# Will this change to a Trainium2 kernel pass its check?

The kernel runs 3 model parts in a row (ditl, santa, persimmon) on the 8 cores of one Trainium2 chip. It is written with Tile and Bass and kept as a source tree under src/, which a build step joins into one file. The check builds it, runs it in the instruction-level simulator with the race detector on, and compares the outputs with a reference. The source before the change passes.

## The change

~~~diff
--- a/src/santa/layer.py
+++ b/src/santa/layer.py
@@ -44,44 +44,25 @@
     weights.up(env, (2, 3))
     at = {name: env.pack_b.at[name][0] for name in env.pack_b.at}
     env.b_up, gains = at["b_up"], (at["g_m"], at["b_m"])
-    landing = [getattr(m, f"zo0{n}")[:] for n in range(4)] + [m.h2s1[:], m.h2s0[:], env.y0_all[:, :, :]]
-    with tc.collective(replica_groups=ALL, shared_outs=landing, sems=5) as cc:
-        rest, one, two = out.Products(env, m, 0, (1, 3, 6, 7)), ln.Second(env, m, 1, c.power3), ln.Second(env, m, 0, c.power4)
-        out.products(env, rest, 3, 1)
+    env.gains = gains
+    env.rest, one = out.Products(env, m, 0, (1, 3, 6, 7)), ln.Second(env, m, 1, c.power3)
+    with tc.collective(replica_groups=ALL, shared_outs=[m.h2s1[:]], sems=1) as cc:
+        out.products(env, env.rest, 3, 1)
         out.sums(env, m, 1, 0, x, 0)
-        out.products(env, rest, 3, 1)
+        out.products(env, env.rest, 3, 1)
         with section(env, "b_ln2", 0) as s:
             out.add(env, m, s, 1, 1, x)
             one.spread(s)
             turns = iter((2, 2, 2, 0))
-            one.level(s, lambda: rest.run(s, next(turns), dve=False))
+            one.level(s, lambda: env.rest.run(s, next(turns), dve=False))
             env.nc.tensor.wait_ge(s.dve.sem, s.dve.n)
             one.turn(s, gains)
-        exchange.gather(cc, 2, m.h2s1[:], m.h21[:], "R p k i -> S p R k i")
-        for i in range(4):
-            give(cc, 0, m, 0, i)
-        env.stream.behind(m.h21)
-        weights.down(env)
-        persimmon.coefficients(env)
-        persimmon.turn_keys(env, range(12), 0)
-        out.add_bias(env, m, 1)
-        ffn.up(env, m, 1, 0, env.b_up)
-        env.stream.pause()
-        ffn.up(env, m, 1, 1, env.b_up)
-        env.stream.pause()
-        out.sums(env, m, 0, 0, x, 0)
-        ditl.finish(env, cc, 4)
-        with section(env, "b_ln2b", 1) as s:
-            out.add(env, m, s, 0, 1, x)
-            two.spread(s)
-        ffn.up(env, m, 1, 2, env.b_up, two.level)
-        env.stream.pause()
-        with section(env, "b_ln2c", 1) as s:
-            two.turn(s, gains)
-        exchange.gather(cc, 3, m.h2s0[:], m.h20[:], "R p k i -> S p R k i")
-        ffn.up(env, m, 1, 3, env.b_up)
-        env.stream.pause()
-        out.add_bias(env, m, 0)
+        exchange.gather(cc, 0, m.h2s1[:], m.h21[:], "R p k i -> S p R k i")
+    env.stream.behind(m.h21)
+    weights.down(env)
+    persimmon.coefficients(env)
+    persimmon.turn_keys(env, range(12), 0)
+    out.add_bias(env, m, 1)
 def down(env, cc, slot, g, nb, between=None, then=None):
     m = env.santa
     part = ffn.down(env, m, g, nb, between)
@@ -97,19 +78,40 @@
     with exchange.on_core_0(env):
         env.nc.sync.dma_start(out=env.outs[1][384 * g : 384 * g + 384, cols].rearrange("(r i) f -> r i f", i=48), in_=env.y1[g][nb])
 def block_1(env):
-    tc, m, stream = env.tc, env.santa, env.stream
-    landing = [m.z0[:], m.z1[:], m.z2[:], m.z3[:], env.y1[1][0:2]]
+    tc, m, stream, x, two = env.tc, env.santa, env.stream, env.ditl.y, ln.Second(env, env.santa, 0, env.consts.power4)
+    landing = [getattr(m, f"zo0{n}")[:] for n in range(4)] + [m.h2s0[:], env.y0_all[:, :, :], m.z0[:], m.z1[:]]
     with tc.collective(replica_groups=ALL, shared_outs=landing, sems=6) as cc:
+        for i in range(4):
+            give(cc, 0, m, 0, i)
+        ffn.up(env, m, 1, 0, env.b_up)
+        stream.pause()
+        ffn.up(env, m, 1, 1, env.b_up)
+        stream.pause()
+        ditl.finish(env, cc, 3)
+        ffn.up(env, m, 1, 2, env.b_up, lambda s: out.add(env, m, s, 0, 0, x))
+        stream.pause()
+        with section(env, "b_ln2b", 1) as s:
+            out.add(env, m, s, 0, 1, x)
+            two.spread(s)
+        ffn.up(env, m, 1, 3, env.b_up, two.level)
+        stream.pause()
+        with section(env, "b_ln2c", 0) as s:
+            two.turn(s, env.gains)
+        exchange.gather(cc, 2, m.h2s0[:], m.h20[:], "R p k i -> S p R k i")
+        out.add_bias(env, m, 0)
         ditl.store(env, (0,))
-        for nb in range(4):
-            down(env, cc, nb, 1, nb)
+        down(env, cc, 4, 1, 0)
+        stream.pause()
+        ditl.store(env, (2,))
+        down(env, cc, 5, 1, 1)
+        stream.pause()
+        persimmon.load_projection(env, 0)
+    with tc.collective(replica_groups=ALL, shared_outs=[m.z2[:], m.z3[:], env.y1[1][0:2]], sems=4) as cc:
+        for nb in (2, 3):
+            down(env, cc, nb - 2, 1, nb)
             stream.pause()
-            if nb == 0:
-                ditl.store(env, (2,))
-            else:
-                persimmon.load_projection(env, nb - 1)
-            if nb > 1:
-                add_up(env, cc, 2 + nb, 1, nb - 2, nb % 2)
+            persimmon.load_projection(env, nb - 1)
+            add_up(env, cc, nb, 1, nb - 2, nb % 2)
 def block_0(env):
     tc, m, c, stream = env.tc, env.santa, env.persimmon, env.stream
     with tc.collective(replica_groups=ALL, shared_outs=[c.hs[:], c.xr[:], env.y1[1][2:4], m.z0[:], m.z1[:]], sems=6) as cc:
~~~

## Review

The diff moves the h2s0 work, the give calls and ditl.finish from the collective of five semaphores that the diff shows ahead of down in src/santa/layer.py into block_1, with new slots and semaphore counts. This look at lines 1 to 80 of the file asks which slots, tiles and helpers that collective uses and in which order.

~~~text
$ cat -n src/santa/layer.py | sed -n '1,80p'
1	from src.common import exchange, warm
2	from src.common.section import section
3	from src.common.types import ALL
4	from src.ditl import layer as ditl
5	from src.persimmon import layer as persimmon
6	from src.persimmon import weights as persimmon_weights
7	from src.santa import attention, ffn, fold, ln, out, plan, qkv, weights
8	def load(env):
9	    env.santa = env.arena.table("b", plan.TABLE)
10	    env.pack_b = fold.load(env, env.santa)
11	    out.build(env, env.santa)
12	def early(env):
13	    nc, m = env.nc, env.santa
14	    env.pack_b.turn(nc, env.arena.bank(3), env.consts.ident)
15	    fold.bias(env, m)
16	    weights.out(env)
17	def give(cc, slot, m, g, i):
18	    nb = out.ORDER[i]
19	    zs = [getattr(m, f"zo{g}{n}")[:] for n in out.ORDER[i - 1 : i + 1]] if i % 2 else None
20	    exchange.scatter(cc, slot + i // 2, getattr(m, f"zo{g}{nb}")[:], getattr(m, f"po{g}{nb}")[:], "R (S i) t f -> S (R i) t f", i=16, wait=i % 2 == 1, acquire=zs)
21	def attention_half(env):
22	    tc, m, x, c = env.tc, env.santa, env.ditl.y, env.consts
23	    landing = [m.xs0[:], m.xs1[:], m.kvs[:]] + [getattr(m, f"zo1{n}")[:] for n in range(4)]
24	    with tc.collective(replica_groups=ALL, shared_outs=landing, sems=5) as cc:
25	        warm.up(env, 2, 7)
26	        ln.first(env, m, x)
27	        exchange.gather(cc, 0, m.xs1[:], m.xt[:, 1], "R p k i -> S p R k i")
28	        env.pack_b.out(env.nc, m.cols[:], "b_q", "b_m")
29	        fold.bias_out(env, m)
30	        qkv.keys_values(env, m)
31	        exchange.gather(cc, 1, m.kvs[:], m.kv[:], "R p k t -> S p R k t")
32	        exchange.gather(cc, 2, m.xs0[:], m.xt[:, 0], "R p k i -> S p R k i")
33	        out.load(env, m)
34	        persimmon.load(env)
35	        env.stream.behind(m.xt, m.kv)
36	        persimmon_weights.keys(env)
37	        weights.up(env, (0, 1))
38	        warm.up(env, 24, 3)
39	        qkv.later(env, m)
40	        attention.run(env, m, out.Products(env, m, 1, (1, 3)))
41	        for i in range(4):
42	            give(cc, 3, m, 1, i)
43	    env.stream.behind(*(getattr(m, f"po1{n}") for n in range(4)))
44	    weights.up(env, (2, 3))
45	    at = {name: env.pack_b.at[name][0] for name in env.pack_b.at}
46	    env.b_up, gains = at["b_up"], (at["g_m"], at["b_m"])
47	    landing = [getattr(m, f"zo0{n}")[:] for n in range(4)] + [m.h2s1[:], m.h2s0[:], env.y0_all[:, :, :]]
48	    with tc.collective(replica_groups=ALL, shared_outs=landing, sems=5) as cc:
49	        rest, one, two = out.Products(env, m, 0, (1, 3, 6, 7)), ln.Second(env, m, 1, c.power3), ln.Second(env, m, 0, c.power4)
50	        out.products(env, rest, 3, 1)
51	        out.sums(env, m, 1, 0, x, 0)
52	        out.products(env, rest, 3, 1)
53	        with section(env, "b_ln2", 0) as s:
54	            out.add(env, m, s, 1, 1, x)
55	            one.spread(s)
56	            turns = iter((2, 2, 2, 0))
57	            one.level(s, lambda: rest.run(s, next(turns), dve=False))
58	            env.nc.tensor.wait_ge(s.dve.sem, s.dve.n)
59	            one.turn(s, gains)
60	        exchange.gather(cc, 2, m.h2s1[:], m.h21[:], "R p k i -> S p R k i")
61	        for i in range(4):
62	            give(cc, 0, m, 0, i)
63	        env.stream.behind(m.h21)
64	        weights.down(env)
65	        persimmon.coefficients(env)
66	        persimmon.turn_keys(env, range(12), 0)
67	        out.add_bias(env, m, 1)
68	        ffn.up(env, m, 1, 0, env.b_up)
69	        env.stream.pause()
70	        ffn.up(env, m, 1, 1, env.b_up)
71	        env.stream.pause()
72	        out.sums(env, m, 0, 0, x, 0)
73	        ditl.finish(env, cc, 4)
74	        with section(env, "b_ln2b", 1) as s:
75	            out.add(env, m, s, 0, 1, x)
76	            two.spread(s)
77	        ffn.up(env, m, 1, 2, env.b_up, two.level)
78	        env.stream.pause()
79	        with section(env, "b_ln2c", 1) as s:
80	            two.turn(s, gains)
~~~

Lines 47 to 80 and the removed lines of the diff show the old order: slots 0 and 1 for give, 2 and 3 for the gathers, 4 for ditl.finish, and out.sums before ditl.finish as a call of its own. The lines printed stop before down and block_1. This look at lines 80 to 150 of src/santa/layer.py asks how many slots each block claims.

~~~text
$ cat -n src/santa/layer.py | sed -n '80,150p'
80	            two.turn(s, gains)
81	        exchange.gather(cc, 3, m.h2s0[:], m.h20[:], "R p k i -> S p R k i")
82	        ffn.up(env, m, 1, 3, env.b_up)
83	        env.stream.pause()
84	        out.add_bias(env, m, 0)
85	def down(env, cc, slot, g, nb, between=None, then=None):
86	    m = env.santa
87	    part = ffn.down(env, m, g, nb, between)
88	    if then:
89	        then(env)
90	    exchange.scatter(cc, slot, getattr(m, f"z{nb}")[:], part[:], "R (S i) t f -> S (R i) t f", i=16)
91	def add_up(env, cc, slot, g, nb, which, b=None):
92	    m, dst = env.santa, env.y1[g][nb]
93	    y = ffn.add_up(env, m, g, nb, which, 4 + nb % 2 if b is None else b, env.persimmon.work if g else None)
94	    exchange.to_core_0(env, cc, slot, [dst[r] for r in range(8)], y, dst)
95	def store(env, g, nb):
96	    cols = slice(nb * 512, (nb + 1) * 512)
97	    with exchange.on_core_0(env):
98	        env.nc.sync.dma_start(out=env.outs[1][384 * g : 384 * g + 384, cols].rearrange("(r i) f -> r i f", i=48), in_=env.y1[g][nb])
99	def block_1(env):
100	    tc, m, stream = env.tc, env.santa, env.stream
101	    landing = [m.z0[:], m.z1[:], m.z2[:], m.z3[:], env.y1[1][0:2]]
102	    with tc.collective(replica_groups=ALL, shared_outs=landing, sems=6) as cc:
103	        ditl.store(env, (0,))
104	        for nb in range(4):
105	            down(env, cc, nb, 1, nb)
106	            stream.pause()
107	            if nb == 0:
108	                ditl.store(env, (2,))
109	            else:
110	                persimmon.load_projection(env, nb - 1)
111	            if nb > 1:
112	                add_up(env, cc, 2 + nb, 1, nb - 2, nb % 2)
113	def block_0(env):
114	    tc, m, c, stream = env.tc, env.santa, env.persimmon, env.stream
115	    with tc.collective(replica_groups=ALL, shared_outs=[c.hs[:], c.xr[:], env.y1[1][2:4], m.z0[:], m.z1[:]], sems=6) as cc:
116	        ffn.up(env, m, 0, 0, env.b_up)
117	        stream.pause()
118	        ditl.store(env, (1, 3))
119	        add_up(env, cc, 1, 1, 2, 1, 6)
120	        ffn.up(env, m, 0, 1, env.b_up)
121	        stream.pause()
122	        persimmon.load_values(env, (0,))
123	        add_up(env, cc, 2, 1, 3, 0, 7)
124	        ffn.up(env, m, 0, 2, env.b_up, persimmon.level(env))
125	        stream.pause()
126	        persimmon.norm(env)
127	        persimmon.share(env, cc, 0, 5)
128	        ffn.up(env, m, 0, 3, env.b_up)
129	        stream.pause()
130	        down(env, cc, 3, 0, 0, persimmon.project(env), persimmon.rotate)
131	        stream.pause()
132	        store(env, 1, 0)
133	        persimmon.load_values(env, (1, 2))
134	        down(env, cc, 4, 0, 1, persimmon.score(env))
135	        stream.pause()
136	        persimmon.load_output(env)
137	        store(env, 1, 1)
138	        store(env, 1, 2)
139	        persimmon.maxima(env)
140	    with tc.collective(replica_groups=ALL, shared_outs=[c.mixes[:], c.ys[:], m.z2[:], m.z3[:], env.y1[0][:, :, :, :]], sems=8) as cc:
141	        down(env, cc, 2, 0, 2, persimmon.exponents(env))
142	        stream.pause()
143	        store(env, 1, 3)
144	        add_up(env, cc, 4, 0, 0, 1)
145	        store(env, 0, 0)
146	        down(env, cc, 3, 0, 3, persimmon.weigh(env))
147	        stream.pause()
148	        persimmon.weigh_rest(env)
149	        persimmon.mix(env, cc, 0)
150	        add_up(env, cc, 5, 0, 1, 0)
~~~

Lines 85 to 112 show that down takes one slot, so the new 0, 1, 2, 3, 4 and 5 are distinct unless ditl.finish uses more than one. The new lambda hands out.add to ffn.up inside its section. From the calls to ffn.up and ffn.down at lines 68 and 87, this look asks when ffn.up invokes its callback and which banks it uses at that time.

~~~text
$ cat -n src/santa/ffn.py | sed -n '1,70p'
1	from src.common.groups import Groups
2	from src.common.section import section
3	from src.common.types import ACT, ADD
4	from src.santa import config as cfg
5	def gelu(env, m, s, g, n, bank, bias):
6	    out = getattr(m, f"hid{g}{n // 2}")[:, n % 2, :].rearrange("p (t s i) -> p s t i", t=3, s=8)
7	    return env.nc.scalar.activation(out, bank[:, 0:384].rearrange("p (s t i) -> p s t i", s=8, t=3), ACT.Gelu_apprx_tanh, bias=m.cols[:, bias + n : bias + n + 1])
8	def up(env, m, g, part, bias, between=None):
9	    nc, a, h2s = env.nc, env.arena, (m.h2s0, m.h2s1)[g]
10	    ws = [env.stream.get(f"b_up{j}") for j in range(4)]
11	    with section(env, f"b_up{g}{part}", part % 2) as s:
12	        groups = Groups(env, s, (4, 5))
13	        for n in (2 * part, 2 * part + 1):
14	            def matmuls(bank):
15	                for k in range(cfg.KT):
16	                    last = nc.tensor.matmul(bank[:, 0:384], ws[k // 4][:, k % 4, n * 128 : (n + 1) * 128], h2s[:, :, k, :], start=k == 0, stop=k == cfg.KT - 1)
17	                return last
18	            groups.run(matmuls, (nc.scalar, s.act, lambda bank: [gelu(env, m, s, g, n, bank, bias)]))
19	            s.free(s.act, a.psum[4 + n % 2])
20	            if between and n % 2 == 0:
21	                between(s)
22	        if g == 0 and part == 3:
23	            nc.scalar.preload_act_table(ACT.Exp)
24	        env.stream.go(nc.tensor)
25	        s.free(s.pe, h2s, *ws)
26	        s.free(s.act, getattr(m, f"hid{g}{part}"), m.cols)
27	def down(env, m, g, nb, between=None):
28	    nc, a, hids = env.nc, env.arena, [getattr(m, f"hid{g}{i}") for i in range(4)]
29	    part = getattr(m, f"part{g}{nb % (4, 3)[g]}")
30	    ws = [env.stream.get(f"b_down{j}") for j in range(4)]
31	    with section(env, f"b_down{g}{nb}", nb % 2) as s:
32	        groups = Groups(env, s, (6, 7) if nb % 2 == 0 else (7, 6))
33	        for t in range(3):
34	            def matmuls(bank):
35	                for k in range(cfg.HID):
36	                    last = nc.tensor.matmul(bank, hids[k // 2][:, k % 2, t * 128 : (t + 1) * 128], ws[k // 2][:, k % 2, nb * 512 : (nb + 1) * 512], start=k == 0, stop=k == cfg.HID - 1)
37	                return last
38	            groups.run(matmuls, (nc.scalar, s.act, lambda bank: [nc.scalar.copy(part[:, t, :], bank)]))
39	            if between:
40	                between(s, t)
41	            s.free(s.act, a.psum[groups.banks[t % 2]])
42	        env.stream.go(nc.tensor)
43	        s.free(s.pe, *hids, *ws)
44	        s.free(s.act, part)
45	    return part
46	def add_up(env, m, g, nb, which, b, stats=None):
47	    nc, a, fold, rows = env.nc, env.arena, env.consts.fold, slice(64 * (nb // 2), 64 * (nb // 2) + 48)
48	    z, ps, cols = getattr(m, f"z{nb}"), env.arena.bank(b), slice(nb % 2 * 512, nb % 2 * 512 + 512)
49	    y, x1 = (m.ya, m.yb)[nb % 2], (m.x10, m.x11)[g]
50	    with section(env, f"b_sum{g}{nb}", which) as s:
51	        for t in range(3):
52	            last = nc.tensor.matmul(ps[rows], fold[:, t, :], z[:, t, :], start=t == 0, stop=t == 2)
53	        if g == 0 and nb == 3:
54	            env.stream.go(nc.tensor)
55	        nc.vector.wait_ge(s.pe.sem, s.pe.up(last))
56	        n = s.dve.up(nc.vector.tensor_tensor(out=y[rows], in0=ps[rows], in1=x1[rows, cols], op=ADD))
57	        s.free(s.dve, *a.banks(b))
58	        if stats is not None:
59	            nc.vector.wait_ge(s.dve.sem, n)
60	            s.dve.up(nc.vector.bn_stats(out=stats[rows, 6 * (nb % 2) : 6 * (nb % 2) + 6], in_=y[rows]))
61	            s.free(s.dve, stats)
62	        s.free(s.pe, z, fold)
63	        s.free(s.dve, y, x1)
64	    return y[rows]
~~~

The changed lines replace out.sums of group 0 by out.add inside the section of ffn.up, and still use out.add_bias. From the calls at lines 51, 54, 72 and 75, this look asks which banks and tiles out.sums, out.add and out.add_bias use, and on which engines and with which waits.

~~~text
$ cat -n src/santa/out.py | sed -n '1,80p'
1	from src.common import bias
2	from src.common.section import section
3	from src.common.types import ADD
4	ORDER = (0, 2, 1, 3)
5	def load(env, m):
6	    halves = [env.ins[name][h : h + 1024] for name in ("santa_b_o", "santa_b_down") for h in (0, 1024)]
7	    bias.load(env.nc.sync, m.brow, halves)
8	def build(env, m):
9	    nc, c = env.nc, env.consts
10	    for lo in (0, 64):
11	        rows = slice(lo, lo + 64)
12	        wide = lambda t: t[rows, rows].unsqueeze(1).broadcast_to([64, 2, 64])
13	        nc.vector.tensor_scalar_mul(m.pairs32[rows].rearrange("p (b f) -> p b f", b=2), wide(c.ident32), 0.5)
14	        nc.vector.tensor_copy(m.pairs16[rows].rearrange("p (b f) -> p b f", b=2), wide(c.ident))
15	class Products:
16	    def __init__(self, env, m, g, banks):
17	        self.env, self.m, self.g, self.banks, self.at, self.busy = env, m, g, banks, 0, {}
18	    def run(self, s, n, dve=True):
19	        nc, m, g, w, mix = self.env.nc, self.m, self.g, self.env.stream.get("b_o"), (self.m.mix0, self.m.mix1)[self.g]
20	        for _ in range(n):
21	            nb, j, b = ORDER[self.at // 3], self.at % 3, self.banks[self.at % len(self.banks)]
22	            count, value, before = self.busy.get(b, (None, 0, None))
23	            if before is s:
24	                nc.tensor.wait_ge(count.sem, value)
25	            bank, part = self.env.arena.bank(b), getattr(m, f"po{g}{nb}")
26	            for h in range(2):
27	                last = nc.tensor.matmul(bank, mix[:, h, 128 * j : 128 * j + 128], w[:, h, 512 * nb : 512 * nb + 512], start=h == 0, stop=h == 1)
28	            eng, count, copy = ((nc.scalar, s.act, nc.scalar.copy), (nc.vector, s.dve, nc.vector.tensor_copy))[self.at % 2 and dve]
29	            eng.wait_ge(s.pe.sem, s.pe.up(last))
30	            self.busy[b] = (count, count.up(copy(part[:, j, :], bank)), s)
31	            s.free(count, part, self.env.arena.psum[b])
32	            self.at += 1
33	        s.free(s.pe, mix, w)
34	def products(env, p, n, which):
35	    with section(env, "b_out", which) as s:
36	        p.run(s, n)
37	def add(env, m, s, g, pair, x):
38	    nc, c, b = env.nc, env.consts, 4 + 2 * (1 - g) + pair
39	    ps, own, cols = env.arena.bank(b), slice(64 * g, 64 * g + 64), slice(512 * pair, 512 * pair + 512)
40	    nc.tensor.matmul(ps, m.pairs16[own], x[own, cols], start=True, stop=False, skip_group_check=True)
41	    halves = [(h, slice(64 * h, 64 * h + 48)) for h in range(2)]
42	    for h, rows in halves:
43	        nc.tensor.matmul(ps[rows], c.ones[32 * h : 32 * h + 1, 0:48], m.brow[32 * h : 32 * h + 1, cols], start=False, stop=False, skip_group_check=True)
44	    zs = [getattr(m, f"zo{g}{pair + 2 * h}") for h in range(2)]
45	    for t in range(3):
46	        for h, rows in halves:
47	            last = nc.tensor.matmul(ps[rows], c.fold[:, t, :], zs[h][:, t, :], start=False, stop=t == 2, skip_group_check=True)
48	    nc.vector.wait_ge(s.pe.sem, s.pe.up(last))
49	    n = s.dve.up(nc.vector.bn_stats(out=work(m, g)[:, 6 * pair : 6 * pair + 6], in_=ps))
50	    nc.scalar.wait_ge(s.dve.sem, n)
51	    x1 = (m.x10, m.x11)[g]
52	    s.act.up(nc.scalar.copy(x1[:, cols], ps))
53	    s.free(s.pe, m.pairs16, x, m.brow, c.ones, c.fold, *zs)
54	    s.free(s.dve, m.work)
55	    s.free(s.act, x1, *env.arena.banks(b))
56	def work(m, g):
57	    return m.work[:, 32 * g : 32 * g + 32]
58	def sums(env, m, g, pair, x, which):
59	    with section(env, "b_x1", which) as s:
60	        add(env, m, s, g, pair, x)
61	def add_bias(env, m, g):
62	    nc, a, c, x1 = env.nc, env.arena, env.consts, (m.x10, m.x11)[g]
63	    with section(env, "b_bd", 0) as s:
64	        for pair in range(2):
65	            b, cols = 6 + pair, slice(512 * pair, 512 * pair + 512)
66	            for h in range(2):
67	                p = slice(64 + 32 * h, 65 + 32 * h)
68	                last = nc.tensor.matmul(a.bank(b)[64 * h : 64 * h + 64], c.ones[p, 0:64], m.brow[p, cols], start=True, stop=True)
69	            nc.vector.wait_ge(s.pe.sem, s.pe.up(last))
70	            s.dve.up(nc.vector.tensor_tensor(out=x1[:, cols], in0=a.bank(b), in1=x1[:, cols], op=ADD))
71	            s.free(s.dve, *a.banks(b))
72	        s.free(s.pe, m.brow, c.ones)
73	        s.free(s.dve, x1)
~~~

Lines 38 to 55 of src/santa/out.py put the group 0 pair 0 sum in bank 6, apart from banks 4 and 5 of ffn.up, and lines 20 and 21 of src/santa/ffn.py call the callback once per part. Open are the section parities in the new order and the bodies of the helpers. From the import at line 2, this grep asks how src/common/section.py handles which and the semaphores.

~~~text
$ grep -rnE . src/common/section.py
1:from contextlib import contextmanager
2:ENGINES = ("pe", "act", "dve", "pool", "sp")
3:class Count:
4:    def __init__(self, sem):
5:        self.sem, self.n = sem, 0
6:    def up(self, inst, by=1):
7:        inst.then_inc(self.sem, by)
8:        self.n += by
9:        return self.n
10:class Section:
11:    def __init__(self, sems, done):
12:        self.done = done
13:        for name, sem in zip(ENGINES, sems):
14:            setattr(self, name, Count(sem))
15:    def free(self, count, *tensors, at=None):
16:        self.done.setdefault((count.sem, count.n if at is None else at), []).extend(t[:] for t in tensors)
17:@contextmanager
18:def section(env, name, which=0):
19:    done = {}
20:    s = Section(env.sems[which], done)
21:    with env.tc.tile_critical(name=name, done=done):
22:        yield s
23:        for e in ENGINES:
24:            c = getattr(s, e)
25:            if c.n:
26:                done.setdefault((c.sem, c.n), [])
~~~

Lines 20 and 60 of src/santa/layer.py show a scatter and a gather call; the change moves the give calls of group 0, on slots 0 and 1 as before, into a collective of six semaphores, and puts the gather of line 60 on slot 0 of a collective of one. From these calls and the import at line 1, this look at src/common/exchange.py asks which semaphores, waits and acquires the scatter, gather and to_core_0 helpers use, and which tiles they name.

~~~text
$ cat -n src/common/exchange.py | sed -n '1,60p'
1	from contextlib import contextmanager
2	from concourse import mybir
3	from concourse.replica_groups import get_cc_xor_peer_info
4	from src.common.types import CORES
5	class Due:
6	    total = {}
7	def _land(cc, slot, inc, wait, acquire, sources=()):
8	    key = (id(cc), slot)
9	    Due.total[key] = Due.total.get(key, 0) + inc
10	    if wait:
11	        cc.wait_inc(cc.sems[slot], Due.total.pop(key), acquire=acquire if isinstance(acquire, list) else [acquire], acquire_for_writing=list(sources))
12	def gather(cc, slot, dst, src, pattern, wait=True, acquire=None):
13	    inc = cc.remote_dma_broadcast_einops(dst, src, remote_sem=cc.sems[slot], repeat=pattern)
14	    _land(cc, slot, inc, wait, dst if acquire is None else acquire)
15	def scatter(cc, slot, dst, src, pattern, wait=True, acquire=None, **sizes):
16	    inc = cc.remote_dma_broadcast_einops(dst, src, remote_sem=cc.sems[slot], rearrange=pattern, sizes=sizes or None)
17	    _land(cc, slot, inc, wait, dst if acquire is None else acquire)
18	def to_core_0(env, cc, slot, dst, src, whole):
19	    for arm in env.tc.SwitchCoreId([mybir.EngineType.Pool], n=128):
20	        rank = arm.logical % CORES
21	        peers = [get_cc_xor_peer_info(arm.logical - rank + r, r, node_id_4=arm.node_id_4) for r in range(CORES)]
22	        to = peers[rank]
23	        cc.remote_dma(dst[rank], src, remote_sem=cc.sems[slot], pid=to.peer_pid, routing_id=to.peer_routing_id, dma_engine_mask=to.peer_dma_mask)
24	        if rank == 0:
25	            cc.wait_inc(cc.sems[slot], sum(p.peer_dma_mask.bit_count() for p in peers), acquire=[whole])
26	def from_core_7(env, cc, slot, dst, src):
27	    for arm in env.tc.SwitchCoreId([mybir.EngineType.Pool], n=128):
28	        rank = arm.logical % CORES
29	        peers = [get_cc_xor_peer_info(arm.logical - rank + 7, 7 ^ r, node_id_4=arm.node_id_4) for r in range(CORES)]
30	        for r, to in enumerate(peers if rank == 7 else ()):
31	            cc.remote_dma(dst, src(r), remote_sem=cc.sems[slot], pid=to.peer_pid, routing_id=to.peer_routing_id, dma_engine_mask=to.peer_dma_mask)
32	        cc.wait_inc(cc.sems[slot], peers[rank].peer_dma_mask.bit_count(), acquire=[dst])
33	@contextmanager
34	def on_core_0(env):
35	    with env.tc.If(env.pid == 0):
36	        yield
~~~

Lines 5 to 17 of src/common/exchange.py show one total per collective and slot, so give twice on slot 0 and twice on slot 1 are closed by the waits of odd i. Open: z0 and z1 now land in the same collective as the zo0 tiles, h2s0 and y0_all. From m.z0 and zo0 in the diff and TABLE at line 9, this grep asks where they lie.

~~~text
$ grep -rnE . src/santa/plan.py
1:from src.common.types import BF16, F32, KB
2:A = 4 * KB
3:T = A + 196 * KB
4:SLOTS = [A + (100 + 8 * i) * KB for i in range(12)]
5:TABLE = {
6:    "wf": ([128, 8, 512], BF16, A + 44 * KB),
7:    "ga": ([128, 2, 2, 8], BF16, A + 58 * KB + 512),
8:    "ga32": ([128, 2, 2, 8], F32, A + 58 * KB + 576),
9:    "fold": ([128, 2, 256], F32, A + 59 * KB),
10:    "rows": ([44, 128], BF16, A + 96 * KB),
11:    "cols": ([128, 44], F32, T + 6688),
12:    "bias": ([128, 4], F32, T + 6880),
13:    "work": ([128, 64], F32, A + 8 * KB),
14:    "brow": ([128, 1024], BF16, A),
15:    "xn": ([128, 1024], BF16, A + 6 * KB),
16:    "xt": ([128, 2, 8, 48], BF16, A + 40 * KB),
17:    "xs0": ([128, 8, 8, 48], BF16, A + 12 * KB),
18:    "xs1": ([128, 8, 8, 48], BF16, A + 18 * KB),
19:    "kv": ([128, 2, 96], BF16, A + 42 * KB),
20:    "kvs": ([128, 8, 2, 96], BF16, A + 64 * KB),
21:    "q": ([128, 2, 768], BF16, A + 28 * KB),
22:    "kt": ([128, 768], BF16, A + 31 * KB),
23:    "vt": ([128, 768], BF16, A + 32 * KB + 512),
24:    "v": ([128, 6, 128], BF16, A + 34 * KB),
25:    "p": ([128, 3, 768], BF16, A + 18 * KB),
26:    "pt": ([128, 2, 768], BF16, A + 24 * KB),
27:    "mixq": ([128, 2, 128], BF16, A + 52 * KB),
28:    "nm": ([128, 12], F32, A + 52 * KB + 512),
29:    "sums": ([128, 12], F32, A + 52 * KB + 576),
30:    "rec": ([128, 12], F32, A + 52 * KB + 640),
31:    "mix0": ([128, 2, 384], BF16, A + 3 * KB + 512),
32:    "mix1": ([128, 2, 384], BF16, A + 2 * KB),
33:    "pairs32": ([128, 128], F32, A + 27 * KB),
34:    "pairs16": ([128, 128], BF16, A + 27 * KB + 512),
35:    **{f"po1{i}": ([128, 3, 512], BF16, SLOTS[5 + i // 2] + i % 2 * 3 * KB) for i in range(4)},
36:    **{f"po0{i}": ([128, 3, 512], BF16, A + (18, 21, 28, 31)[i] * KB) for i in range(4)},
37:    **{f"zo{g}{i}": ([128, 3, 512], BF16, SLOTS[8 + 2 * g + i // 2] + i % 2 * 3 * KB) for g in range(2) for i in range(4)},
38:    "x11": ([128, 1024], F32, A + 12 * KB),
39:    "x10": ([128, 1024], F32, A + 16 * KB),
40:    "xn21": ([128, 1024], BF16, A + 36 * KB),
(52 lines in all)
~~~

A second open point is ditl.finish, which the new order runs before out.add of pair 0, with slot 3. From ditl.finish and y0_all in the diff, this grep over src asks where finish, y0_all and the tile env.ditl.y are set, written and read.

~~~text
$ grep -rnE 'def finish|y0_all|ditl\.y\b|def store|def arena|class Arena|def table' src
src/ditl/layer.py:73:def finish(env, cc, slot):
src/ditl/layer.py:75:    exchange.to_core_0(env, cc, slot, [env.y0_all[r] for r in range(8)], m.y[:], env.y0_all[:, :, :])
src/ditl/layer.py:76:def store(env, parts):
src/ditl/layer.py:81:            env.nc.sync.dma_start(out=rows.rearrange("i r f -> r i f"), in_=env.y0_all[:, p : p + n, :])
src/common/arena.py:4:class Arena:
src/common/arena.py:18:    def table(self, layer, rows):
src/common/env.py:8:        self.y0_all = self.nc.dram_tensor("y0_all", [8, 128, 1024], BF16)
src/santa/layer.py:22:    tc, m, x, c = env.tc, env.santa, env.ditl.y, env.consts
src/santa/layer.py:47:    landing = [getattr(m, f"zo0{n}")[:] for n in range(4)] + [m.h2s1[:], m.h2s0[:], env.y0_all[:, :, :]]
src/santa/layer.py:95:def store(env, g, nb):
src/santa/attention.py:51:    def finish(self, i):
src/persimmon/layer.py:59:def finish(env):
src/persimmon/values.py:30:def finish(env, m):
~~~

Lines 31 to 40 of src/santa/plan.py give mix0, pairs16, the po0 and the zo0 tiles, but the output stops before z0, h2s0 and the hid and part tiles. The grep over src found finish at line 73 of src/ditl/layer.py and y0_all as DRAM at src/common/env.py line 8. This look at the end of the table asks where z0, z1, h20, h2s0 and part10 lie.

~~~text
$ cat -n src/santa/plan.py | sed -n '36,60p'
36	    **{f"po0{i}": ([128, 3, 512], BF16, A + (18, 21, 28, 31)[i] * KB) for i in range(4)},
37	    **{f"zo{g}{i}": ([128, 3, 512], BF16, SLOTS[8 + 2 * g + i // 2] + i % 2 * 3 * KB) for g in range(2) for i in range(4)},
38	    "x11": ([128, 1024], F32, A + 12 * KB),
39	    "x10": ([128, 1024], F32, A + 16 * KB),
40	    "xn21": ([128, 1024], BF16, A + 36 * KB),
41	    "xn20": ([128, 1024], BF16, A + 2 * KB),
42	    "h21": ([128, 16, 48], BF16, A + 24 * KB),
43	    "h20": ([128, 16, 48], BF16, A + 25 * KB + 512),
44	    "h2s1": ([128, 8, 16, 48], BF16, A + 40 * KB),
45	    "h2s0": ([128, 8, 16, 48], BF16, A + 52 * KB),
46	    **{f"hid{g}{i}": ([128, 2, 384], BF16, A + (28 + 6 * g) * KB + 1536 * i) for g in range(2) for i in range(4)},
47	    **{f"part1{i}": ([128, 3, 512], BF16, A + (20, 23, 0)[i] * KB) for i in range(3)},
48	    **{f"part0{i}": ([128, 3, 512], BF16, A + (52 + 3 * i) * KB) for i in range(4)},
49	    **{f"z{i}": ([128, 3, 512], BF16, A + (64 + 3 * i) * KB) for i in range(4)},
50	    "ya": ([128, 512], BF16, A + 5 * KB),
51	    "yb": ([128, 512], BF16, A + 6 * KB),
52	}
~~~

Lines 44 to 49 of src/santa/plan.py put z0 and z1 at A+64 to A+70 KB and h2s0 at A+52 to A+64 KB; line 37 puts zo0 in SLOTS[8] and SLOTS[9]. The hazard: weights.down and the keys now come before zo0 is claimed. From weights.down in the diff and SLOTS at line 4, this grep asks which slots the weight tiles claim.

~~~text
$ grep -rnE 'SLOTS|stream\.(load|put|add|start|take|behind|queue|ask|at)\b|A \+ \(?(6[0-9]|7[0-9]|16[0-9]|17[0-9])\b|\("b_(up|down|o)|b_down' src
src/ditl/layer.py:21:    bias.load(nc.sync, m.brow, [env.ins[name][:] for name in ("ditl_b_o", "ditl_b_down")])
src/ditl/layer.py:47:        env.stream.behind(m.xt)
src/ditl/layer.py:65:    env.stream.behind(m.mix0, m.mix1)
src/ditl/plan.py:30:    "brow": ([128, 1024], BF16, A + 76 * KB),
src/ditl/plan.py:40:    "mixes": ([128, 8, 2, 64], BF16, A + 60 * KB),
src/ditl/plan.py:41:    "h2": ([128, 8, 128], BF16, A + 62 * KB),
src/ditl/plan.py:42:    "gate0": ([128, 1024], F32, A + 68 * KB),
src/ditl/plan.py:43:    "gate1": ([128, 1024], F32, A + 72 * KB),
src/ditl/weights.py:4:    env.stream.load(f"a_mod{part}", [128, cols.stop - cols.start], lambda t: [(t[:], env.ins["ditl_w_mod"][:, cols])], slot=(0, 6)[part])
src/ditl/weights.py:7:        env.stream.load(f"a_{name}{j}", [128, 4, 1024], lambda t, j=j: [(t[:], tiled(env.ins[f"ditl_w_{name}"], 4 * j, 4))], slot=slots[j])
src/ditl/weights.py:9:    env.stream.load("a_qkv", [128, 3, 8, 128], lambda t: [(t[:, i], env.ins[f"ditl_w_{n}"].rearrange("(p k) c -> p k c", k=8)) for i, n in enumerate("qkv")], slot=2)
src/ditl/weights.py:15:        env.stream.load(f"a_up{j}", [128, 8, 512], lambda t, part=part: [(t[:], tiled(env.ins["ditl_w_up"], 0, 8, part))], slot=(10, 11, 0, 1, 2, 3, 4, 5)[j])
src/common/stream.py:3:SLOTS = 12
src/common/stream.py:9:        self.sems = [env.tc.alloc_semaphore(f"slot{i}") for i in range(SLOTS + 3)]
src/common/stream.py:27:        at = RING + slot * SLOT if slot < SLOTS else CACHE + (slot - SLOTS) * SLOT
src/santa/layer.py:35:        env.stream.behind(m.xt, m.kv)
src/santa/layer.py:43:    env.stream.behind(*(getattr(m, f"po1{n}") for n in range(4)))
src/santa/layer.py:63:        env.stream.behind(m.h21)
src/santa/plan.py:4:SLOTS = [A + (100 + 8 * i) * KB for i in range(12)]
src/santa/plan.py:20:    "kvs": ([128, 8, 2, 96], BF16, A + 64 * KB),
src/santa/plan.py:35:    **{f"po1{i}": ([128, 3, 512], BF16, SLOTS[5 + i // 2] + i % 2 * 3 * KB) for i in range(4)},
src/santa/plan.py:37:    **{f"zo{g}{i}": ([128, 3, 512], BF16, SLOTS[8 + 2 * g + i // 2] + i % 2 * 3 * KB) for g in range(2) for i in range(4)},
src/santa/plan.py:49:    **{f"z{i}": ([128, 3, 512], BF16, A + (64 + 3 * i) * KB) for i in range(4)},
src/santa/weights.py:3:    ins, load, shape = env.ins, env.stream.load, dict(p=128, k=8)
src/santa/weights.py:7:    env.stream.load("b_o", [128, 2, 2048], lambda t: [(t[:], tiled(env.ins["santa_w_o"], 0, 2))], slot=7)
src/santa/weights.py:10:        env.stream.load(f"b_up{j}", [128, 4, 1024], lambda t, j=j: [(t[:], tiled(env.ins["santa_w_up"], 4 * j, 4))], slot=j)
src/santa/weights.py:13:        env.stream.load(f"b_down{j}", [128, 2, 2048], lambda t, j=j: [(t[:], tiled(env.ins["santa_w_down"], 2 * j, 2))], slot=4 + j)
src/santa/ffn.py:30:    ws = [env.stream.get(f"b_down{j}") for j in range(4)]
src/santa/ffn.py:31:    with section(env, f"b_down{g}{nb}", nb % 2) as s:
src/santa/out.py:6:    halves = [env.ins[name][h : h + 1024] for name in ("santa_b_o", "santa_b_down") for h in (0, 1024)]
src/santa/out.py:19:        nc, m, g, w, mix = self.env.nc, self.m, self.g, self.env.stream.get("b_o"), (self.m.mix0, self.m.mix1)[self.g]
src/persimmon/weights.py:4:        env.stream.load(f"c_k{j}", [128, 8, 512], lambda t, j=j: [(t[:], w[:, 8 * j : 8 * j + 8, :])], slot=12 + j)
src/persimmon/weights.py:8:        env.stream.load(f"c_v{j}", [128, 8, 512], lambda t, j=j: [(t[:], w[:, 8 * j : 8 * j + 8, :])], slot=8 + j)
src/persimmon/weights.py:11:    env.stream.load(f"c_w{n}", [128, 16, 256], lambda t: [(t[:], env.ins[f"persimmon_w_{n}"].rearrange("(p k) c -> p k c", k=16))], slot=9 + i)
src/persimmon/weights.py:13:    env.stream.load("c_o", [128, 16, 256], lambda t: [(t[:], env.ins["persimmon_w_o"].rearrange("(k p) c -> p k c", p=128))], slot=11)
~~~

Lines 7 to 13 of src/santa/weights.py put b_down in slots 4 to 7, apart from zo0 in SLOTS[8] and SLOTS[9], so that claim closes. Now persimmon.coefficients and turn_keys run before give reads po00 to po03 at A+18 to A+34 KB. From those diff calls, this grep asks which persimmon tiles lie there and what both functions write.

~~~text
$ grep -rnE ': \(\[.*A \+ \(?[123]?[0-9]\b|^[A-Z]+ = |turn_keys|coefficients|def (turn|load)|\.kt|wide|coef' src/persimmon
src/persimmon/config.py:2:EPS = 1e-5
src/persimmon/config.py:3:SCALE = 0.125
src/persimmon/config.py:4:KT = D // 128
src/persimmon/config.py:5:ROPE = 16
src/persimmon/layer.py:4:def load(env):
src/persimmon/layer.py:7:def coefficients(env):
src/persimmon/layer.py:10:    prepare.coefficients(env, env.persimmon)
src/persimmon/layer.py:12:def turn_keys(env, ns, which):
src/persimmon/layer.py:14:def load_projection(env, i):
src/persimmon/layer.py:16:def load_values(env, js):
src/persimmon/layer.py:18:def load_output(env):
src/persimmon/plan.py:2:A = 4 * KB
src/persimmon/plan.py:3:T = A + 196 * KB
src/persimmon/plan.py:4:TABLE = {
src/persimmon/plan.py:5:    "xn": ([128, 1024], BF16, A + 34 * KB),
src/persimmon/plan.py:6:    "h": ([128, 16, 48], BF16, A + 38 * KB),
src/persimmon/plan.py:10:    "qd": ([48, 4, 2, 64], BF16, A + 3 * KB),
src/persimmon/plan.py:11:    "v": ([48, 4, 64], BF16, A + 39 * KB + 512),
src/persimmon/plan.py:12:    "rot": ([48, 2, 4, 64], F32, A + 26 * KB),
src/persimmon/plan.py:13:    "t2": ([48, 2, 4, 64], F32, A + 10 * KB),
src/persimmon/plan.py:18:    "vp": ([64, 192], F32, A + 34 * KB),
src/persimmon/plan.py:19:    "mixes": ([128, 8, 2, 48], BF16, A + 36 * KB + 512),
src/persimmon/plan.py:29:    "e9": ([128, 24, 9], F32, A + 34 * KB + 768),
src/persimmon/plan.py:30:    "small": ([128, 4, 32], F32, A + 35 * KB + 608),
src/persimmon/plan.py:31:    "mix": ([128, 2, 48], BF16, A + 9 * KB + 256),
src/persimmon/plan.py:32:    "gb": ([128, 2, 16], BF16, A + 9 * KB + 448),
src/persimmon/plan.py:33:    "gains": ([48, 2, 64], BF16, A + 9 * KB + 512),
src/persimmon/plan.py:34:    "angle": ([48, 2, 16], BF16, A + 9 * KB + 768),
src/persimmon/plan.py:36:    "sf": ([48, 2, 32], F32, A + 8 * KB + 512),
src/persimmon/plan.py:37:    "work": ([128, 32], F32, A + 8 * KB + 768),
src/persimmon/plan.py:39:    "ss": ([48, 24], F32, A + 9 * KB),
src/persimmon/ln.py:21:        wide = lambda i: m.gb[:, i, :].unsqueeze(2).broadcast_to([128, 16, 48])
src/persimmon/ln.py:23:        n = s.dve.up(nc.vector.tensor_tensor(out=t, in0=ps.rearrange("p (k t) -> p k t", k=16), in1=wide(0), op=MUL))
src/persimmon/ln.py:25:        s.dve.up(nc.vector.tensor_tensor(out=m.h[:], in0=t, in1=wide(1), op=ADD))
src/persimmon/prepare.py:4:def load(env, m):
src/persimmon/prepare.py:15:def coefficients(env, m):
src/persimmon/rotate.py:7:    coef = lambda t, w: t[:].unsqueeze(2).broadcast_to([48, 2, 4, w])
src/persimmon/rotate.py:17:        s.dve.up(tt(out=rot, in0=v, in1=coef(m.cf, 64), op=MUL))
src/persimmon/rotate.py:18:        s.dve.up(tt(out=t2[:, :, :, 0:n], in0=v[:, :, :, n : 2 * n], in1=coef(m.sf, 2 * n)[:, :, :, 0:n], op=MUL))
src/persimmon/rotate.py:19:        dve(s, tt(out=t2[:, :, :, n : 2 * n], in0=v[:, :, :, 0:n], in1=coef(m.sf, 2 * n)[:, :, :, n : 2 * n], op=MUL))
(45 lines in all)
~~~

The printed lines of src/persimmon, cut at 40 of 45, list one tile between A+18 and A+34 KB, rot, at src/persimmon/plan.py line 12; what coefficients and turn_keys write was not shown. Left open are the parities of two.spread, two.level and two.turn, now 1, 1, 0. From ln.Second in the diff, this look asks which counts and banks cross from one section to the next.

~~~text
$ cat -n src/santa/ln.py | sed -n '1,80p'
1	from src.common import norm, warm
2	from src.common.section import section
3	from src.common.types import ACT, ADD, BF16, MUL
4	from src.santa import config as cfg
5	from src.santa import out
6	def halves(ap):
7	    return ap.rearrange("p k (g i) -> p g k i", g=2)[:, :, :, 0:48]
8	def first(env, m, x):
9	    nc, c, a = env.nc, env.consts, env.arena
10	    with section(env, "b_ln1") as s:
11	        ready = norm.normalise(nc, s, m.xn[:], norm.chunks(x), m.work, 3, cfg.EPS, c.minus_half, c.power2, idle=warm.pace(env, 7))[-1]
12	        banks = norm.places(env, 0, 8)
13	        one, two = norm.turn(nc, s, banks, [m.xn[:, k:1024:8] for k in range(8)], c.ident[:], [ready] * 2)
14	        for i, (eng, up, n, lo, hi, copy) in enumerate(((nc.vector, s.dve, one, 0, 5, nc.vector.tensor_copy), (nc.scalar, s.act, two, 5, 8, nc.scalar.copy))):
15	            eng.wait_ge(s.pe.sem, n)
16	            src = halves(a.bank(i).bitcast(BF16)[:, 0 : (hi - lo) * 128].rearrange("p (k t) -> p k t", k=hi - lo))
17	            up.up(copy(m.xt[:, :, lo:hi, :], src))
18	        nc.scalar.preload_act_table(ACT.Exp)
19	        s.free(s.dve, x, m.xn, m.work, m.xt, c.power2, *a.banks(0))
20	        s.free(s.act, m.xt, *a.banks(0))
21	        s.free(s.pe, c.ident, m.xn, c.ones, c.blocks, *a.banks(7))
22	        s.free(s.pool, c.power2, c.minus_half)
23	class Second:
24	    def __init__(self, env, m, g, power):
25	        self.env, self.m, self.g, self.nc, self.w, self.power = env, m, g, env.nc, out.work(m, g), power
26	    def spread(self, s):
27	        norm.square(self.nc, s, self.w, 2)
28	        s.free(s.dve, self.m.work)
29	    def level(self, s, idle=lambda: None):
30	        m, c, g = self.m, self.env.consts, self.g
31	        x1, xn = ((m.x10, m.xn20), (m.x11, m.xn21))[g]
32	        norm.level(self.nc, s, xn[:], norm.chunks(x1), self.w, 2, cfg.EPS, c.minus_half, self.power, m.pairs32, self.env.arena.bank(0), idle)
33	        s.free(s.pe, m.pairs32)
34	        s.free(s.dve, x1, xn, m.work, self.power, *self.env.arena.banks(0))
35	        s.free(s.pool, self.power, c.minus_half)
36	    def turn(self, s, cols):
37	        nc, m, c, a, g = self.nc, self.m, self.env.consts, self.env.arena, self.g
38	        xn, h2 = ((m.xn20, m.h20), (m.xn21, m.h21))[g]
39	        for b, ks in ((0, range(0, 5)), (2, range(5, 8))):
40	            tiles = [a.bank(b).bitcast(BF16)[:, 128 * i : 128 * i + 128] for i in range(len(ks))]
41	            for dst, k in zip(tiles, ks):
42	                last = nc.tensor.transpose(dst, xn[:, 128 * k : 128 * k + 128], c.ident[:])
43	            n = s.pe.up(last)
44	            (nc.vector, nc.scalar)[b // 2].wait_ge(s.pe.sem, n)
45	            for src, k in zip(tiles, ks):
46	                for h in range(2):
47	                    tile = k + 8 * h
48	                    gain, shift = (m.cols[:, i + tile : i + tile + 1] for i in cols)
49	                    if b == 0:
50	                        s.dve.up(nc.vector.tensor_scalar(out=h2[:, tile, :], in0=src[:, 64 * h : 64 * h + 48], scalar1=gain, scalar2=shift, op0=MUL, op1=ADD))
51	                    else:
52	                        s.act.up(nc.scalar.activation(h2[:, tile, :], src[:, 64 * h : 64 * h + 48], ACT.Identity, bias=shift, scale=gain))
53	        s.free(s.pe, xn, c.ident)
54	        s.free(s.dve, h2, m.cols, *a.banks(0))
55	        s.free(s.act, h2, m.cols, *a.banks(2))
~~~

Lines 26 to 55 of src/santa/ln.py carry no count between sections; each method takes the section passed in, so parities 1, 1 and 0 leave no stale count there. Still open: Groups, Tile's release of remote sources, the address of env.ditl.y and the body of turn_keys. Does the changed kernel pass the check?

## Verdict

1. The change ends the second collective after the h2s1 gather, moves the give calls, sums, second norm and h2s0 gather of group 0 into block_1, puts out.add of pair 0 inside b_up12 and two.level inside b_up13.
2. Slots: give 0 and 1, gather 2, finish 3, down 4 and 5, then 0 to 3 in the next collective; exchange.py lines 5 to 17 keep one total per collective and slot. Closed.
3. Landings: zo0 lies in SLOTS[8] and SLOTS[9], b_down in slots 4 to 7 (santa/weights.py line 13), so weights.down does not hold zo0. h2s0 ends at A+64 KB, where z0 begins (plan.py lines 45 and 49). Closed.
4. Banks: the sum uses bank 6, b_up12 banks 4 and 5 (out.py line 38, ffn.py line 12). out.add waits on the counts of its own section; Groups was not read, so its count for ACT is open.
5. po0 now has to outlast coefficients and turn_keys; the persimmon table shows one tile starting in A+18 to A+34 KB, rot. The body of turn_keys is open.
6. The greatest risk: part11 (A+23 to A+26 KB) overlaps h20, now sent in the same collective, and c_w may load over zo0 in slot 9 before that collective ends. Tile's release of sources and landings was not read; x10 over po00 was the same pattern. Open, likely ordered by Tile.

Forecast: passes.

## The check

~~~text
tile_stack_ditl_santa_persimmon.py: 50 modules, 2001 lines
Relative error of output 0 in the simulator: 2.409e-03
Relative error of output 1 in the simulator: 4.862e-03
Relative error of output 2 in the simulator: 5.115e-03
1 passed
~~~

## What the pass rests on

The run passed, so the open points of Tile's releases came out ordered, but the pass shows no reason. The arrivals of zo0 that b_up12 and b_ln2b read, with the acquire list of give in src/santa/layer.py lines 17 to 20, look like the guard. This grep asks where lib/concourse/tile.py defines wait_inc, acquire and shared_outs.

~~~text
$ grep -rnE 'def wait_inc|acquire|shared_outs|def remote_dma|def collective' lib/concourse/tile.py
(library or docs, not printed)
~~~

The grep pointed to lib/concourse/tile.py lines 629 to 692 for the rules of acquire and the sources, and to lines 727 to 801 for wait_inc. From those, this look asks whether a source of a remote transfer may be overwritten, and a landing read, without being named in the wait.

~~~text
$ cat -n lib/concourse/tile.py | sed -n '608,687p'
(library or docs, not printed)
~~~

From the grep of lib/concourse/tile.py, lines 727 to 801, this look asks what a wait with a shared slot does at the build and at run time.

~~~text
$ cat -n lib/concourse/tile.py | sed -n '727,806p'
(library or docs, not printed)
~~~

Does the first down need a slot apart from that of ditl.finish?

The change brings ditl.finish and the first two down scatters into one collective, and gives finish slot 3 and the first down slot 4. The store of y0_all on core 0 then waits on a count that the y sends alone reach. With slot 3 for both, the z0 arrivals from one peer raise the same count; a peer's z0 scatter does not wait for another peer's y send. The wait of the store could then be met with a y part missing, so the race detector should report a SemaphoreRace on core 0.

~~~diff
--- a/src/santa/layer.py
+++ b/src/santa/layer.py
@@ -100,7 +100,7 @@
         exchange.gather(cc, 2, m.h2s0[:], m.h20[:], "R p k i -> S p R k i")
         out.add_bias(env, m, 0)
         ditl.store(env, (0,))
-        down(env, cc, 4, 1, 0)
+        down(env, cc, 3, 1, 0)
         stream.pause()
         ditl.store(env, (2,))
         down(env, cc, 5, 1, 1)
~~~

The build should succeed, and the simulator should stop with a SemaphoreRace on core 0, likely at the dma_start of ditl.store that reads y0_all, since z0 arrivals can raise the count of slot 3.

~~~text
tile_stack_ditl_santa_persimmon.py: 50 modules, 2001 lines
E   concourse.bass_interp.WorkerRaceCondition: Worker process crashed during simulation: 1 (exit code 1)
E   Worker 1 raised bass_rust.SemaphoreRace: core 0 (I-3581) increments semaphore 134:collective_6_88 from 112 to 114 and is ordered neither after SP (I-14551)'s wait for it >= 112 nor after core 4 (I-3203) (incremented it to 24), core 5 (I-3204) (incremented it to 32), core 2 (I-3208) (incremented it to 48), core 3 (I-3209) (incremented it to 64), core 7 (I-3202) (incremented it to 72), core 0 (I-3205) (incremented it to 88), core 1 (I-3207) (incremented it to 104), core 6 (I-3201) (incremented it to 112), which that wait counted: on hardware it may land first and be what that wait saw instead.
1 failed
~~~

## Why

In the changed src/santa/layer.py, ditl.finish and the first two down scatters share one collective: finish uses slot 3, the scatters to z0 and z1 use slots 4 and 5, and the check passed. Moving only z0's scatter to slot 3 made worker 1 raise SemaphoreRace: an increment by core 0 from 112 to 114 was ordered neither after an SP wait for at least 112 nor after the increments that wait counted. That wait is likely the one ahead of ditl.store's read of y0_all. The runs do not isolate what orders part11 over h20, or the load into slot 9 over zo0. In these runs, finish's arrivals held on a slot that no other transfer in their collective used, and failed on one shared with z0's scatter.

Read before the verdict: src/santa/layer.py:1-80, src/santa/layer.py:80-150, src/santa/ffn.py:1-70, src/santa/out.py:1-80, src/common/exchange.py:1-60, src/santa/plan.py:36-60, src/santa/ln.py:1-80.
